# Will this change to a Trainium2 kernel pass its check?

The kernel runs 3 model parts in a row (bitnet, griffin, tinyllama) on the 8 cores of one Trainium2 chip. It is written with Tile and Bass and kept as a source tree under src/, which a build step joins into one file. The check builds it, runs it in the instruction-level simulator with the race detector on, and compares the outputs with a reference. The source before the change passes.

## The change

~~~diff
--- a/src/griffin/down.py
+++ b/src/griffin/down.py
@@ -15,13 +15,13 @@
     return ready
 def begin(f, g, w):
     with section(f, "griffin_down_begin") as s:
-        feed(f, g, w, ((0, 0), (1, 0), (0, 1)))
-        s.finish(f.pe, f.pe.at, w.wmd0, w.wmd1, *g.hidG0, g.hidG1[0], f.banks[0], f.banks[4])
+        feed(f, g, w, ((0, 0), (1, 0)))
+        s.finish(f.pe, f.pe.at, w.wmd0, w.wmd1, g.hidG0[0], g.hidG1[0], f.banks[0], f.banks[4])
 def run(f, g, w, t):
     nc, ys, outs = f.nc, (g.yy0, g.yy1), (f.banks[0][:, :256], f.banks[4][:, :256])
     with section(f, "griffin_down") as s:
-        ready = feed(f, g, w, ((2, 0), (1, 1), (3, 0), (2, 1), (3, 1)))
-        s.finish(f.pe, f.pe.at, w.wmd1, w.wmd2, w.wmd3, g.hidG1[1], *g.hidG2, *g.hidG3)
+        ready = feed(f, g, w, ((0, 1), (2, 0), (1, 1), (3, 0), (2, 1), (3, 1)))
+        s.finish(f.pe, f.pe.at, w.wmd0, w.wmd1, w.wmd2, w.wmd3, g.hidG0[1], g.hidG1[1], *g.hidG2, *g.hidG3)
         for i, y in enumerate(ys):
             nc.vector.wait_ge(f.pe.sem, ready[i])
             n = f.dve.up(nc.vector.tensor_tensor(out=y[:], in0=outs[i], in1=g.x1[:, i, :], op=OP.add))
--- a/src/schedule.py
+++ b/src/schedule.py
@@ -98,13 +98,13 @@
     back = f.place("bitnet_back", hand_back.PLAN)
     own, shared = hand_back.landings(f)
     with gather(f, spreads=[g.uG0, g.uG1], home=[own[:], shared[:]]) as wire:
-        f.stream.load("behind_x0", griffin_loads.out(f, w) + hidden[:1], behind=g.xG1)
+        f.stream.load("behind_x0", griffin_loads.out(f, w), behind=g.xG1)
         branches.run(f, g, w)
         hand_back.turn(f, b, back)
         exchange(wire, (g.uG0, g.uG1), (g.u0, g.u1), home=[(lambda r: own[r], back.own[:]), (lambda r: shared[r], back.shared[:])])
     warm.wait(f, "u", 16)
     with gather(f, spreads=[g.mG0, g.mG1, g.zG0, g.zG1, g.stats], hops=2) as wire:
-        f.stream.load("behind_u", hidden[1:3], behind=g.uG1)
+        f.stream.load("behind_u", hidden[:3], behind=g.uG1)
         gates.run(f, g, w)
         exchange(wire, (g.mG0, g.mG1), (g.m0, g.m1))
         f.ids.read(f.nc.scalar)
~~~

## Review

The change moves one hidden load from behind_x0 to behind_u and one feed pair from begin to run. What does src/schedule.py hold around those loads, and where do begin and run of the down projection stand?

~~~text
$ cat -n src/schedule.py | sed -n '60,139p'
60	        exchange_heads(wire, mixed[:2], mine[:2])
61	        down.clear_repeats(f, w)
62	        attend.last_softmaxes(f, m)
63	        f.ids.read(f.nc.tensor)
64	        attend.last_values(f, m, 2)
65	        attend.last_values(f, m, 3)
66	        mix_out.early(f, m, w, 0)
67	        mix_out.early(f, m, w, 1)
68	        exchange_heads(wire, mixed[2:], mine[2:])
69	        f.stream.load("behind_mix3", hidden[4:], behind=[m.mixG3])
70	        lift.turn_own(f, m)
71	        mix_out.early(f, m, w, 2)
72	        mix_out.last(f, m, b, w)
73	        exchange(wire, (b.zG0, b.zG1, b.zG2), (b.z0, b.z1, b.z2), row=(b.stats, b.row))
74	    f.stream.load("behind_z", lower + griffin_loads.branches(f, gw), behind=b.zG2[:1])
75	    warm.wait(f, "z", 10)
76	    with gather(f, spreads=[b.hidG0, b.hidG1, b.hidG2, (b.remG, b.remG), g.xG0, g.xG1, g.stats], hops=2) as wire:
77	        gate_up.run(f, b, w)
78	        pieces = [Piece(landing, hid[:]) for landing, hid in ((b.hidG0, b.hid0), (b.hidG1, b.hid1), (b.hidG2, b.hid2))]
79	        pieces.append(Piece((b.remG, b.remG), b.rem[:64, :], place=lambda t, r: t[64 * (r % 2) : 64 * (r % 2) + 64, r // 2]))
80	        wire.hops(pieces, STAGGERED)
81	        prepare.run(f, g)
82	        warm.wait(f, "hid", 8)
83	        f.stream.load("behind_hid", griffin_loads.gate_r(f, gw) + griffin_loads.gate_i(f, gw), behind=[b.remG])
84	        down.run(f, b, w, g)
85	        exchange(wire, (g.xG0, g.xG1), (g.z0, g.z1), row=(g.stats, g.row))
86	def exchange_heads(wire, landings, mixes):
87	    pieces = [Piece((t, t), mix[:], place=lambda t, r: t[:, r], senders=GROUPS) for t, mix in zip(landings, mixes)]
88	    wire.hops(pieces, [(hop, i) for hop in (1, 2) for i in range(len(pieces))])
89	def exchange(wire, landings, sources, row=None, home=()):
90	    pieces = [Piece(landing, source[:]) for landing, source in zip(landings, sources)]
91	    if row:
92	        pieces.append(Piece(row[0], row[1][:1, :], place=lambda t, r: t[r % 4 : r % 4 + 1]))
93	    wire.hops(pieces, [(hop, i) for hop in (1, 2) for i in range(len(pieces))], home)
94	def griffin(f, b, g, w, e, t, tw):
95	    k, _ = tiny_loads.past(f, e)
96	    hidden = griffin_loads.hidden(f, w)
97	    warm.wait(f, "x0", 10, bank=6)
98	    back = f.place("bitnet_back", hand_back.PLAN)
99	    own, shared = hand_back.landings(f)
100	    with gather(f, spreads=[g.uG0, g.uG1], home=[own[:], shared[:]]) as wire:
101	        f.stream.load("behind_x0", griffin_loads.out(f, w) + hidden[:1], behind=g.xG1)
102	        branches.run(f, g, w)
103	        hand_back.turn(f, b, back)
104	        exchange(wire, (g.uG0, g.uG1), (g.u0, g.u1), home=[(lambda r: own[r], back.own[:]), (lambda r: shared[r], back.shared[:])])
105	    warm.wait(f, "u", 16)
106	    with gather(f, spreads=[g.mG0, g.mG1, g.zG0, g.zG1, g.stats], hops=2) as wire:
107	        f.stream.load("behind_u", hidden[1:3], behind=g.uG1)
108	        gates.run(f, g, w)
109	        exchange(wire, (g.mG0, g.mG1), (g.m0, g.m1))
110	        f.ids.read(f.nc.scalar)
111	        warm.wait(f, "m", 40)
112	        f.stream.load("behind_m", hidden[3:], behind=g.mG1)
113	        griffin_mix_out.run(f, g, w, (b.y0, b.y1))
114	        exchange(wire, (g.zG0, g.zG1), (g.zb0, g.zb1), row=(g.stats, g.row))
115	    warm.wait(f, "z1", 8)
116	    landings = (g.hidG0, g.hidG1, g.hidG2, g.hidG3)
117	    back, last = f.place("griffin_back", griffin_back.PLAN), griffin_back.landing(f)
118	    with gather(f, spreads=[*landings, t.xG, e.stats], home=[last[:]], hops=2) as wire:
119	        f.stream.load("behind_z1", [k] + griffin_loads.down(f, w) + tiny_loads.queries(f, tw)[:1], behind=g.zG1[:1])
120	        griffin_gate_up.run(f, g, w)
121	        wire.hops([Piece(landing, hid[:]) for landing, hid in zip(landings, (g.hid0, g.hid1, g.hid2, g.hid3))], STAGGERED)
122	        griffin_down.begin(f, g, w)
123	        tiny_prepare.rotation(f, t)
124	        tiny_prepare.turn_keys(f, e, (0, 1, 2, 3), (1, 2, 3, 5))
125	        f.stream.load("behind_hid2", tiny_loads.keys_values(f, tw) + tiny_loads.queries(f, tw)[1:], behind=g.hidG3)
126	        griffin_down.run(f, g, w, e)
127	        griffin_back.turn(f, g, back)
128	        exchange(wire, (t.xG,), (e.z,), row=(e.stats, e.row), home=[(lambda r: last[r], back.own[:])])
129	    residual.turn(f, g, e)
130	    tiny_prepare.turn_keys(f, e, (4, 5, 6, 7, 8, 9, 10, 11), (5, 6, 7, 1, 2, 5, 6, 7))
131	    return own, shared, last
132	def tinyllama(f, e, t, w, own, shared, last):
133	    t = t.__class__({**vars(t), **vars(e)})
134	    f.stream.load("behind_x3", tiny_loads.past(f, e)[1:] + tiny_loads.out(f, w), behind=t.xG)
135	    with gather(f, sends=[t.mixG[:], t.yG[:LAST]]) as wire:
136	        qkv.run(f, t, w)
137	        tiny_attend.run(f, t)
138	        wire.send(t.mixG[:], t.mix[:], "R p j b -> S p j R b")
139	        hand_back.store(f, own, shared)
~~~

The source shows hidden[:1] at line 101 behind g.xG1 and hidden[1:3] at line 107 behind g.uG1, with begin at line 122 and run at 126. What does the whole of down.py show about feed, the banks and the finish calls?

~~~text
$ cat -n src/griffin/down.py | sed -n '1,50p'
1	from concourse import mybir
2	from src.common.lines import section
3	from src.common.norm import squares_row
4	from src.common.vectors import col
5	from src.griffin.config import TOKENS
6	from src.griffin.feed import half
7	from src.tinyllama.config import TOKENS as NEXT
8	ACT, OP = mybir.ActivationFunctionType, mybir.AluOpType
9	def feed(f, g, w, steps):
10	    landed, weights, ready = (g.hidG0, g.hidG1, g.hidG2, g.hidG3), (w.wmd0, w.wmd1, w.wmd2, w.wmd3), [0, 0]
11	    for piece, side in steps:
12	        for i in (0, 1):
13	            output = (f.banks[4 * i][:, :256], weights, i)
14	            ready[i] = f.pe.up(half(f, output, landed, piece, side, first=piece == side == 0, last=piece == 3 and side == 1))
15	    return ready
16	def begin(f, g, w):
17	    with section(f, "griffin_down_begin") as s:
18	        feed(f, g, w, ((0, 0), (1, 0), (0, 1)))
19	        s.finish(f.pe, f.pe.at, w.wmd0, w.wmd1, *g.hidG0, g.hidG1[0], f.banks[0], f.banks[4])
20	def run(f, g, w, t):
21	    nc, ys, outs = f.nc, (g.yy0, g.yy1), (f.banks[0][:, :256], f.banks[4][:, :256])
22	    with section(f, "griffin_down") as s:
23	        ready = feed(f, g, w, ((2, 0), (1, 1), (3, 0), (2, 1), (3, 1)))
24	        s.finish(f.pe, f.pe.at, w.wmd1, w.wmd2, w.wmd3, g.hidG1[1], *g.hidG2, *g.hidG3)
25	        for i, y in enumerate(ys):
26	            nc.vector.wait_ge(f.pe.sem, ready[i])
27	            n = f.dve.up(nc.vector.tensor_tensor(out=y[:], in0=outs[i], in1=g.x1[:, i, :], op=OP.add))
28	            s.finish(f.dve, n, f.banks[4 * i], g.x1, y)
29	            nc.scalar.wait_ge(f.dve.sem, n)
30	            f.act.up(nc.scalar.activation(out=t.z[:, i, :], in_=y[:, TOKENS - NEXT :], func=ACT.Copy, scale=col(f, "tinyllama_g_a", i)))
31	        s.finish(f.act, f.act.at, t.z)
32	        squares_row(f, s, [[(0, t.sq[:, i, :], y[:, TOKENS - NEXT :]) for i, y in enumerate(ys)]], t.row, NEXT, f.banks[5], [t.sq])
33	        s.finish(f.act, f.act.at, *ys, f.vectors.cols)
~~~

hidG0[1] is finished at down.py line 19 before the change. What are the loads hidden, out and down, and what pieces does each list hold?

~~~text
$ cat -n src/griffin/loads.py | sed -n '1,50p'
1	from src.common.stream import near_far
2	def piece(f, t, name, j, count):
3	    return near_far(f, t, f.ins[name], lambda rows: rows.rearrange("(r j p) c -> j p r c", j=count, p=128)[j])
4	def pieces(f, tensors, name):
5	    return [piece(f, t, name, j, len(tensors)) for j, t in enumerate(tensors)]
6	def narrow_pieces(f, tensors, name):
7	    loads = []
8	    for j, t in enumerate(tensors):
9	        parts = []
10	        for at in range(0, t.shape[2], 256):
11	            view = lambda rows: rows.rearrange("(r j p) c -> j p r c", j=len(tensors), p=128)[j]
12	            parts += near_far(f, t, f.ins[name], view, slice(at, at + 256), slice(at, at + 256))[1]
13	        loads.append((t, parts))
14	    return loads
15	def branches(f, w):
16	    u, y = pieces(f, (w.wu0, w.wu1), "griffin_w_u"), pieces(f, (w.wy0, w.wy1), "griffin_w_y")
17	    return [u[0], y[0], u[1], y[1]]
18	def gate_r(f, w):
19	    return pieces(f, (w.wr0, w.wr1), "griffin_w_r")
20	def gate_i(f, w):
21	    return pieces(f, (w.wi0, w.wi1), "griffin_w_i")
22	def out(f, w):
23	    return pieces(f, (w.wo0, w.wo1), "griffin_w_o")
24	def hidden(f, w):
25	    g, u = narrow_pieces(f, (w.wmg0, w.wmg1), "griffin_w_mgate"), narrow_pieces(f, (w.wmu0, w.wmu1), "griffin_w_mup")
26	    return [g[0], u[0], g[1], u[1]]
27	def down(f, w):
28	    return pieces(f, (w.wmd0, w.wmd1, w.wmd2, w.wmd3), "griffin_w_mdown")
~~~

loads.py lines 24 to 26 order hidden as wmg0, wmu0, wmg1, wmu1, so the first of them, wmg0, is moved; its line 1 names src/common/stream.py. How does a load wait, and on which ring and count does each transfer rise?

~~~text
$ cat -n src/common/stream.py | sed -n '1,60p'
1	from concourse import bass
2	from src.common.lines import Line, section
3	RING = 8
4	SHARE = 16384
5	def near_far(f, t, src, view, cols=slice(None), out=slice(None)):
6	    half, parts = src.shape[0] // 2, []
7	    for other in (False, True):
8	        rows = src[bass.ds(f.ids.die(f.nc.sync, other) * half, half), cols]
9	        n = t.shape[1] // 2
10	        parts.append((t[:, n * other : n * (other + 1), out], view(rows)))
11	    return (t, parts)
12	class Stream:
13	    def __init__(self, f):
14	        self.f = f
15	        self.ring = [Line(f.tc, f"load{i}") for i in range(RING)]
16	        self.turn = 0
17	        self.fine = False
18	    def issue(self, s, loads, after=None, engine=None):
19	        landed = []
20	        engine = engine or self.f.nc.sync
21	        if after and loads:
22	            engine.wait_ge(after[0].sem, after[1])
23	        for tensor, parts in loads:
24	            line = self.ring[self.turn % RING]
25	            self.turn += 1
26	            if line.at:
27	                engine.wait_ge(line.sem, line.at)
28	            for out, src in (piece for part in parts for piece in self.pieces(*part)):
29	                line.up(engine.dma_start(out=out, in_=src), 16)
30	            s.finish(line, line.at, tensor)
31	            landed.append((line, line.at))
32	        return landed
33	    def pieces(self, out, src):
34	        if not self.fine or len(out.shape) != 3 or out.shape[0] < 64:
35	            return [(out, src)]
36	        step = max(1, SHARE // (out.shape[0] // 16 * out.shape[2] * 2))
37	        spans = [slice(k, min(k + step, out.shape[1])) for k in range(0, out.shape[1], step)]
38	        return [(out[:, span], src[:, span]) for span in spans]
39	    def load(self, name, loads, engine=None, behind=()):
40	        with section(self.f, name) as s:
41	            if behind:
42	                sp = self.f.nc.sync
43	                sp.keepalive_nop([sp.lower_ap(t[:]) for t in behind])
44	            self.issue(s, loads, engine=engine)
45	            if behind:
46	                s.finish(self.ring[(self.turn - 1) % RING], self.ring[(self.turn - 1) % RING].at, *behind)
~~~

stream.py line 2 takes Line and section from lines.py. What do a finish and the end of a section do with the tensors named in them?

~~~text
$ cat -n src/common/lines.py | sed -n '1,60p'
1	from contextlib import contextmanager
2	class Line:
3	    def __init__(self, tc, name):
4	        self.sem, self.at = tc.alloc_semaphore(name), 0
5	    def up(self, inst, by=1):
6	        inst.then_inc(self.sem, by)
7	        self.at += by
8	        return self.at
9	class Section:
10	    def __init__(self):
11	        self.done = {}
12	    def finish(self, line, value, *tensors):
13	        self.done.setdefault((line.sem, value), []).extend(t[:] for t in tensors)
14	@contextmanager
15	def section(f, name):
16	    lines = f.engines + f.stream.ring
17	    for line in lines:
18	        line.at = 0
19	    s = Section()
20	    with f.tc.tile_critical(name=name, done=s.done):
21	        yield s
22	        for line in lines:
23	            if line.at:
24	                s.done.setdefault((line.sem, line.at), [])
~~~

The moved load fills wmg0, and narrow pieces of it may be read by the gate and up projection. Where is wmg0 placed, loaded and read, and which other tensors have placement lines?

~~~text
$ grep -rnE 'wm[gud]|hid[0-3G%]|hid\{|"hid|wo[01]?\b|griffin_down|griffin_gate_up' src/griffin
src/griffin/down.py:10:    landed, weights, ready = (g.hidG0, g.hidG1, g.hidG2, g.hidG3), (w.wmd0, w.wmd1, w.wmd2, w.wmd3), [0, 0]
src/griffin/down.py:17:    with section(f, "griffin_down_begin") as s:
src/griffin/down.py:19:        s.finish(f.pe, f.pe.at, w.wmd0, w.wmd1, *g.hidG0, g.hidG1[0], f.banks[0], f.banks[4])
src/griffin/down.py:22:    with section(f, "griffin_down") as s:
src/griffin/down.py:24:        s.finish(f.pe, f.pe.at, w.wmd1, w.wmd2, w.wmd3, g.hidG1[1], *g.hidG2, *g.hidG3)
src/griffin/mix_out.py:9:    with section(f, "griffin_wo") as s:
src/griffin/mix_out.py:11:        outputs, landed = [(out, (w.wo0, w.wo1), i) for i, out in enumerate(outs)], (g.mG0, g.mG1)
src/griffin/mix_out.py:14:        s.finish(f.pe, f.pe.at, w.wo0, w.wo1, *flat(landed))
src/griffin/plan.py:41:    PLAN[f"hid{_j}"] = ("work", (2048, 2560, 3072, 0)[_j], [128, 256])
src/griffin/plan.py:42:    PLAN.update(landing(f"hidG{_j}", "wide", 4096 * _j, [128, 4, 256]))
src/griffin/plan.py:48:    "wo": ("stem", 8192, 2, 256),
src/griffin/plan.py:49:    "wmg": ("front", 0, 2, 512),
src/griffin/plan.py:50:    "wmu": ("front", 16384, 2, 512),
src/griffin/plan.py:51:    "wmd": ("side", 0, 4, 256),
src/griffin/loads.py:23:    return pieces(f, (w.wo0, w.wo1), "griffin_w_o")
src/griffin/loads.py:25:    g, u = narrow_pieces(f, (w.wmg0, w.wmg1), "griffin_w_mgate"), narrow_pieces(f, (w.wmu0, w.wmu1), "griffin_w_mup")
src/griffin/loads.py:28:    return pieces(f, (w.wmd0, w.wmd1, w.wmd2, w.wmd3), "griffin_w_mdown")
src/griffin/gate_up.py:13:        outputs, landed = [(outs[j], ((w.wmg0, w.wmg1), (w.wmu0, w.wmu1))[j // 4], j % 4) for j in range(8)], (g.zG0, g.zG1)
src/griffin/gate_up.py:27:        s.finish(f.pe, ready, w.wmg0, w.wmu0, w.wmg1, w.wmu1, *flat(landed))
src/griffin/gate_up.py:33:    out = (g.hid0, g.hid1, g.hid2, g.hid3)[i]
~~~

stream.py line 43 puts an SP reader on the tiles behind, and lines 24 to 28 rotate eight ring lines; lines.py line 20 hands finish to tile_critical. Which matmuls and waits does half in griffin/feed.py emit for one piece and side?

~~~text
$ cat -n src/griffin/feed.py | sed -n '1,50p'
1	def half(f, output, landed, piece, far, first=False, last=False):
2	    out, weights, chunk = output
3	    for r in range(4):
4	        lhsT = weights[piece][:, 4 * far + r, 128 * chunk : 128 * (chunk + 1)]
5	        inst = f.nc.tensor.matmul(out, lhsT=lhsT, rhs=landed[piece][far][:, r, :], start=first and r == 0, stop=last and r == 3)
6	    return inst
7	def near(f, outputs, landed, let_out=None):
8	    for piece in range(len(landed)):
9	        for i, output in enumerate(outputs):
10	            inst = half(f, output, landed, piece, 0, first=piece == 0)
11	            if let_out and piece == i == 0:
12	                let_out(inst)
13	def far(f, output, landed):
14	    for piece in range(len(landed)):
15	        inst = half(f, output, landed, piece, 1, last=piece == len(landed) - 1)
16	    return f.pe.up(inst)
17	def flat(landed):
18	    return [t for pair in landed for t in pair]
~~~

The grep put wmg at front 0 to 16384, wmd in side, and hidG in wide at plan.py lines 41 to 51. What else lies in front and wide in the griffin plan?

~~~text
$ cat -n src/griffin/plan.py | sed -n '1,70p'
1	from src.common.arena import F32, landing
2	PLAN = {
3	    "diag": ("fix", 3200, [128, 2, 4, 128]),
4	    **landing("stats", "last", 16384, [4, 256], F32),
5	    "soft": ("fix", 5248, [128, 2], F32),
6	    "half_r": ("fix", 5280, [128, 2], F32),
7	    "half_i": ("fix", 5312, [128, 2], F32),
8	    "bsum": ("fix", 5344, [128, 2], F32),
9	    "row": ("last", 18432, [1, 256], F32),
10	    "tmp": ("fix", 5376, [128, 2], F32),
11	    "z0": ("work", 4864, [128, 256]),
12	    "z1": ("work", 5376, [128, 256]),
13	    "sq": ("work", 3840, [128, 2, 256]),
14	    "rbc": ("work", 5888, [128, 256], F32),
15	    "p": ("work", 6912, [128, 2, 260]),
16	    "u0": ("work", 7968, [128, 256]),
17	    "u1": ("work", 8480, [128, 256]),
18	    "side": ("work", 8992, [128, 2, 256]),
19	    "m0": ("work", 0, [128, 256]),
20	    "m1": ("work", 512, [128, 256]),
21	    "zb0": ("work", 1024, [128, 256]),
22	    "zb1": ("work", 1536, [128, 256]),
23	    "x1": ("work", 11840, [128, 2, 256], F32),
24	    "branch": ("tail", 15360, [128, 2, 256], F32),
25	    "keep": ("tail", 15360, [128, 2, 256], F32),
26	    "rest": ("tail", 17408, [128, 2, 256], F32),
27	    "open": ("tail", 19456, [128, 2, 256], F32),
28	    "feed": ("wide", 16384, [128, 2, 256], F32),
29	    "trail": ("wide", 18432, [128, 2, 256], F32),
30	    "yy0": ("work", 4864, [128, 256]),
31	    "yy1": ("work", 5376, [128, 256]),
32	}
33	for _j in (0, 1):
34	    PLAN.update(landing(f"xG{_j}", "pair", 4096 * _j, [128, 4, 256]))
35	    PLAN.update(landing(f"uG{_j}", "pair", 8192 + 4096 * _j, [128, 4, 256]))
36	    PLAN.update(landing(f"mG{_j}", "wide", 4096 * _j, [128, 4, 256]))
37	    PLAN.update(landing(f"zG{_j}", "pair", 4096 * _j, [128, 4, 256]))
38	    for _i, _n in enumerate(("t", "gel", "v")):
39	        PLAN[f"{_n}{_j}"] = ("tail", 15360 + 1024 * (3 * _j + _i), [128, 256], F32)
40	for _j in range(4):
41	    PLAN[f"hid{_j}"] = ("work", (2048, 2560, 3072, 0)[_j], [128, 256])
42	    PLAN.update(landing(f"hidG{_j}", "wide", 4096 * _j, [128, 4, 256]))
43	WEIGHTS = {
44	    "wu": ("last", 0, 2, 256),
45	    "wy": ("last", 8192, 2, 256),
46	    "wr": ("stem", 19968, 2, 256),
47	    "wi": ("stem", 0, 2, 256),
48	    "wo": ("stem", 8192, 2, 256),
49	    "wmg": ("front", 0, 2, 512),
50	    "wmu": ("front", 16384, 2, 512),
51	    "wmd": ("side", 0, 4, 256),
52	}
53	WEIGHTS = {f"{n}{j}": (zone, at + 16 * cols * j, [128, 8, cols]) for n, (zone, at, count, cols) in WEIGHTS.items() for j in range(count)}
~~~

wmg0 starts at front 0 on plan.py line 49, and its load now comes later. Which other tensors of src are placed in front, and at which offsets?

~~~text
$ grep -rnE '"front"|"wide"' src
src/griffin/plan.py:28:    "feed": ("wide", 16384, [128, 2, 256], F32),
src/griffin/plan.py:29:    "trail": ("wide", 18432, [128, 2, 256], F32),
src/griffin/plan.py:36:    PLAN.update(landing(f"mG{_j}", "wide", 4096 * _j, [128, 4, 256]))
src/griffin/plan.py:42:    PLAN.update(landing(f"hidG{_j}", "wide", 4096 * _j, [128, 4, 256]))
src/griffin/plan.py:49:    "wmg": ("front", 0, 2, 512),
src/griffin/plan.py:50:    "wmu": ("front", 16384, 2, 512),
src/schedule.py:31:    m, b, w = f.place("front", FRONT), f.place("back", BACK), f.place("bitnet_w", WEIGHTS)
src/common/arena.py:7:    "front": 32768,
src/common/arena.py:9:    "wide": 21120,
src/tinyllama/plan.py:11:    "x": ("front", 14176, [64, 256]),
src/tinyllama/plan.py:15:    "mixG": ("front", 1536, [128, 4, 8, 24]),
src/tinyllama/plan.py:16:    "yG": ("front", 3072, [64, 8, 256]),
src/tinyllama/plan.py:17:    "rbc": ("front", 7168, [128, 24], F32),
src/tinyllama/plan.py:18:    "qn": ("front", 7264, [128, 4, 24]),
src/tinyllama/plan.py:19:    "kvn": ("front", 7456, [128, 24]),
src/tinyllama/plan.py:20:    "q": ("front", 7520, [128, 6, 96]),
src/tinyllama/plan.py:21:    "k2": ("front", 8672, [128, 24]),
src/tinyllama/plan.py:22:    "v2": ("front", 8736, [24, 2, 64]),
src/tinyllama/plan.py:23:    "p0": ("front", 8992, [128, 664]),
src/tinyllama/plan.py:24:    "p1": ("front", 10336, [128, 664]),
src/tinyllama/plan.py:25:    "pT": ("front", 11680, [128, 5, 192]),
src/tinyllama/plan.py:26:    "pTn": ("front", 13600, [24, 192]),
src/tinyllama/plan.py:27:    "mix": ("front", 13984, [128, 4, 24]),
src/tinyllama/plan.py:28:    "y": ("front", 14688, [64, 256]),
src/tinyllama/plan.py:29:    "part": ("front", 15200, [128, 8], F32),
src/tinyllama/plan.py:30:    "peak": ("front", 15232, [128, 2], F32),
src/tinyllama/plan.py:31:    "total": ("front", 15264, [128, 2], F32),
src/tinyllama/plan.py:32:    "inv": ("front", 15296, [128, 2], F32),
src/tinyllama/plan.py:33:    "rot": ("front", 15360, [128, 128]),
src/tinyllama/plan.py:39:    "wo": ("front", 24576, [128, 16, 256]),
src/bitnet/plan.py:30:    FRONT[f"mixG{_h}"] = ("wide", 5120 * _h, [128, 5, 320])
src/bitnet/plan.py:47:    "remG": ("wide", 15360, [128, 4, 320]),
src/bitnet/plan.py:51:    BACK.update(landing(f"hidG{_j}", "wide", 5120 * _j, [128, 4, 320]))
src/bitnet/plan.py:56:    "wkv0": ("front", 0, [128, 10, 256]),
src/bitnet/plan.py:57:    "wkv1": ("front", 5120, [128, 10, 256]),
src/bitnet/plan.py:67:    WEIGHTS[f"wq{_i}"] = ("front", 10240 + 5120 * _i, [128, 5, 512])
~~~

A write traced between begin and run on bytes of wmd0 (side 0) or hidG0 far (wide) that run still reads would destroy them. Hazards to decide: that overlap, the bank 0 and 4 sums held over turn_keys, ring counts, and wmg0 after uG1. What does the TinyLlama plan place in side, front and elsewhere?

~~~text
$ cat -n src/tinyllama/plan.py | sed -n '1,60p'
1	from src.common.arena import F32, landing
2	EARLY = {
3	    **landing("stats", "fix", 5408, [4, 48], F32),
4	    "row": ("last", 19648, [1, 48], F32),
5	    "z": ("fix", 5792, [128, 2, 48]),
6	    "mask": ("fix", 5984, [128, 2, 24]),
7	    "sq": ("last", 19456, [128, 2, 48]),
8	    "k": ("deep", 0, [128, 24, 320]),
9	    "v": ("deep", 15360, [128, 5, 24, 64]),
10	    "kT": ("tail", 0, [128, 12, 640]),
11	    "x": ("front", 14176, [64, 256]),
12	}
13	LATE = {
14	    **landing("xG", "stem", 16384, [128, 4, 2, 48]),
15	    "mixG": ("front", 1536, [128, 4, 8, 24]),
16	    "yG": ("front", 3072, [64, 8, 256]),
17	    "rbc": ("front", 7168, [128, 24], F32),
18	    "qn": ("front", 7264, [128, 4, 24]),
19	    "kvn": ("front", 7456, [128, 24]),
20	    "q": ("front", 7520, [128, 6, 96]),
21	    "k2": ("front", 8672, [128, 24]),
22	    "v2": ("front", 8736, [24, 2, 64]),
23	    "p0": ("front", 8992, [128, 664]),
24	    "p1": ("front", 10336, [128, 664]),
25	    "pT": ("front", 11680, [128, 5, 192]),
26	    "pTn": ("front", 13600, [24, 192]),
27	    "mix": ("front", 13984, [128, 4, 24]),
28	    "y": ("front", 14688, [64, 256]),
29	    "part": ("front", 15200, [128, 8], F32),
30	    "peak": ("front", 15232, [128, 2], F32),
31	    "total": ("front", 15264, [128, 2], F32),
32	    "inv": ("front", 15296, [128, 2], F32),
33	    "rot": ("front", 15360, [128, 128]),
34	}
35	WEIGHTS = {
36	    "wq0": ("last", 0, [128, 8, 512]),
37	    "wq1": ("last", 8192, [128, 8, 512]),
38	    "wkv": ("deep", 30720, [128, 16, 128]),
39	    "wo": ("front", 24576, [128, 16, 256]),
40	}
~~~

In the change hidG0 far moves to run, while rotation and turn_keys stand between begin and run. Which exact writes do their bodies make, and can any reach the bytes of wmd0, hidG0 far or banks 0 and 4?

~~~text
$ cat -n src/tinyllama/prepare.py | sed -n '16,50p'
16	            n = f.pool.up(nc.gpsimd.affine_select(out=view, in_=view, pattern=[[8, 24]], compare_op=OP.is_ge, fill=FAR, base=7 - base, channel_multiplier=-1))
17	        s.finish(f.pool, n, t.mask)
18	def rotation(f, t):
19	    nc = f.nc
20	    cos, sin = col(f, "tinyllama_cos"), col(f, "tinyllama_sin")
21	    rot, eye = (x[:].rearrange("p (b h e) -> p b h e", b=2, h=2) for x in (t.rot, f.consts.ident))
22	    with section(f, "tinyllama_rotation") as s:
23	        f.dve.up(nc.vector.memset(t.q[:], 0.0))
24	        f.dve.up(nc.vector.memset(t.total[:], 1.0))
25	        f.dve.up(nc.vector.tensor_scalar(out=rot[:, :, 1, :], in0=eye[:, :, 0, :], scalar1=sin, scalar2=None, op0=OP.mult))
26	        n = f.dve.up(nc.vector.tensor_scalar(out=rot[:, :, 0, :], in0=eye[:, :, 1, :], scalar1=sin, scalar2=-1.0, op0=OP.mult, op1=OP.mult))
27	        nc.vector.wait_ge(f.dve.sem, n)
28	        n = f.dve.up(nc.vector.scalar_tensor_tensor(out=t.rot[:], in0=f.consts.ident[:], scalar=cos, in1=t.rot[:], op0=OP.mult, op1=OP.add))
29	        s.finish(f.dve, n, t.rot, t.q, t.total, f.consts.ident, f.vectors.cols)
30	def turn_keys(f, t, pairs, banks):
31	    nc, freed = f.nc, {}
32	    with section(f, f"tinyllama_keys{pairs[0]}") as s:
33	        for i, (pair, bank) in enumerate(zip(pairs, banks)):
34	            if bank in freed:
35	                nc.tensor.wait_ge(*freed[bank])
36	            view = narrow(f.banks[bank], 640)
37	            for j in range(5):
38	                for b in (0, 1):
39	                    inst = nc.tensor.transpose(view[64 * b : 64 * b + 64, 128 * j : 128 * (j + 1)], t.k[:, 2 * pair + b, 64 * j : 64 * (j + 1)], f.consts.ident[:])
40	            n = f.pe.up(inst)
41	            if i % 2:
42	                nc.vector.wait_ge(f.pe.sem, n)
43	                line, at = f.dve, f.dve.up(nc.vector.tensor_copy(out=t.kT[:, pair, :], in_=view))
44	            else:
45	                nc.scalar.wait_ge(f.pe.sem, n)
46	                line, at = f.act, f.act.up(nc.scalar.copy(out=t.kT[:, pair, :], in_=view))
47	            freed[bank] = (line.sem, at)
48	            s.finish(line, at, t.kT, f.banks[bank])
49	        s.finish(f.pe, n, t.k, f.consts.ident)
~~~

schedule.py lines 119, 125 and 134 pass loads named past, queries, keys_values and out. Which TinyLlama tensors do these loads fill between begin and run?

~~~text
$ cat -n src/tinyllama/loads.py | sed -n '1,40p'
1	from concourse import bass
2	from src.common.stream import near_far
3	def past(f, t):
4	    k, v = f.ins["tinyllama_k_past"][:, 0], f.ins["tinyllama_v_past"][:, 0]
5	    slots = v.rearrange("b (p j) e -> j p b e", j=5)
6	    return [(t.k, [(t.k[:], k.rearrange("b (p j) e -> p b (j e)", j=5))]), (t.v, [(t.v[:, j], slots[j]) for j in range(5)])]
7	def keys_values(f, w):
8	    parts = []
9	    for i, name in enumerate(("tinyllama_w_k", "tinyllama_w_v")):
10	        parts += near_far(f, w.wkv, f.ins[name], chunks, out=slice(64 * i, 64 * i + 64))[1]
11	    return [(w.wkv, parts)]
12	def queries(f, w):
13	    src, loads = f.ins["tinyllama_w_q"], []
14	    for other, t in enumerate((w.wq0, w.wq1)):
15	        rows = src[bass.ds(f.ids.die(f.nc.sync, bool(other)) * 1024, 1024), :]
16	        loads.append((t, [(t[:], chunks(rows))]))
17	    return loads
18	def chunks(rows):
19	    return rows.rearrange("(k p) c -> p k c", p=128)
20	def out(f, w):
21	    return [(w.wo, [(w.wo[:], f.ins["tinyllama_w_o"][:, :].rearrange("(k p) c -> p k c", p=128))])]
~~~

No TinyLlama tensor lies in side or wide, turn_keys at schedule.py line 124 takes banks 1, 2, 3 and 5, and wkv and wq lie in deep and last, so those lines show no overlap with wmd0 or hidG0. The hidden load, the banks and the finish lists have been compared. Does the check on the changed kernel agree?

## Verdict

1. The change moves the wmg0 load from behind xG1 to behind uG1, and half (0, 1) of the down projection from begin to run.
2. wmg0: the load order wo0, wo1, wmg0, wmu0, wmg1 stays, so stream.py lines 24 to 27 give the same ring lines. xG1 finishes at the wo1 line, after the SP read of line 43 in program order. gate_up.py names wmg0 at lines 13 and 27, in a run that schedule.py calls later, at line 120. The plans show no tenant of front 0 to 8192 between schedule.py lines 101 and 107.
3. Lists: begin reads wmd0, wmd1, hidG0[0], hidG1[0]; run reads wmd0 to wmd3 and the remaining landings. The new finish calls name these, that of begin also banks 0 and 4, and f.pe.at follows the last half, so no tile is freed early. PE counts restart per section, and ready uses run's own counts.
4. Sums: the order of halves over both sections is unchanged. first still occurs in begin, last in run. turn_keys at schedule.py line 124 uses banks 1, 2, 3 and 5, not 0 or 4.
5. Longer lives weigh most: between the sections, rotation writes front, kT lies in tail, wkv in deep and wq in last. wmd0 is in side, hidG0 in wide. No overlap was found.

Forecast: passes.

## The check

~~~text
tile_stack_bitnet_griffin_tinyllama.py: 44 modules, 1753 lines
Relative error of output 0 in the simulator: 6.139e-03
Relative error of output 1 in the simulator: 7.782e-03
Relative error of output 2 in the simulator: 7.733e-03
1 passed
~~~

## What the pass rests on

The check passed with errors between 6.139e-03 and 7.782e-03 in the three outputs, so it agrees with the review. The change makes wmd0 and hidG0[1] live past begin to run, while rotation is traced between them. If rot of src/tinyllama/plan.py line 33 lay on the far half of wmd0, would the check find its bytes in the matmuls of run?

The change rests on the buffer choice that keeps rot off wmd0. run now reads wmd0[:, 4:8], the bytes 2048 to 4095 of side, and is traced after rotation at schedule.py line 123, which writes rot. The edit puts rot at side 2048, 256 bytes long, over the first 128 columns of wmd0[:, 4]. At the edges of these sections Tile orders the two aliases, rot and wmd0, as traced: the writes of rot wait for begin's finish of wmd0, and run reads afterwards. Nothing restores the weights, so the first matmul of half (0, 1) should read bytes of rot through wmd0. The kernel before the change read that half already in begin.

~~~diff
--- a/src/tinyllama/plan.py
+++ b/src/tinyllama/plan.py
@@ -30,7 +30,7 @@
     "peak": ("front", 15232, [128, 2], F32),
     "total": ("front", 15264, [128, 2], F32),
     "inv": ("front", 15296, [128, 2], F32),
-    "rot": ("front", 15360, [128, 128]),
+    "rot": ("side", 2048, [128, 128]),
 }
 WEIGHTS = {
     "wq0": ("last", 0, [128, 8, 512]),
~~~

Bad read: the build likely succeeds, and the simulator should stop in section griffin_down at a PE matmul of half in griffin/feed.py, whose wmd0 operand should hold bytes last written through late_rot, likely reported as potentially conflicting.

~~~text
tile_stack_bitnet_griffin_tinyllama.py: 44 modules, 1753 lines
E   concourse.bass_interp.WorkerFailure: Worker process crashed during simulation: 1 (exit code 1), 2 (exit code 1), 3 (exit code 1), 5 (exit code 1), 7 (exit code 1), 8 (exit code 1)
E   Worker 1 raised RuntimeError: Attempt to read data for sbuf tensor timed_kernel/griffin_w_wmd0_269 (id: 182) accessed memory that's potentially conflicting with
E     - timed_kernel/late_rot_303 (debug: Some(OpDebugInfo(OpDebugInfoData { op_name: None, tensorizer_id: None, filename: Some("tile_stack_bitnet_griffin_tinyllama.py"), lineno: Some(37), bass_funcname: Some("common_arena__Arena.place"), kernel_name: Some("test_tile_stack_bitnet_griffin_tinyllama:timed_kernel"), 
E    [len(self.mem_ids) = 235]
E   caused by RuntimeError: in instruction I-22891: OpDebugInfo(OpDebugInfoData { op_name: None, tensorizer_id: None, filename: Some("tile_stack_bitnet_griffin_tinyllama.py"), lineno: Some(1067), bass_funcname: Some("griffin_feed__half"), kernel_name: Some("test_tile_stack_bitnet_griffin_tinyllama:timed_kernel"), 
E   (The other workers' errors are in this exception's `raised`, and on stderr.)
1 failed
~~~

## Why

In src/griffin/down.py the change moves half (0, 1) from begin to run, so run, traced after rotation in src/schedule.py, still reads wmd0 and hidG0[1]. The plans put wmd0 in side, hidG0 in wide, and rot, q and total, which rotation writes, in front; the check passed. With rot moved to side 2048, on the far half of wmd0, the run stopped at a matmul of half in src/griffin/feed.py: its read of wmd0 met bytes potentially conflicting with late_rot. This bears out the placement of rot; no run shows rot at side 2048 with half (0, 1) still in begin, and none isolates hidG0[1], the finish lists or the later wmg0 load. In these runs, the kernel held where rot lay apart from wmd0, and failed where rot lay on bytes of wmd0 that a matmul traced later read.

Read before the verdict: src/schedule.py:60-139, src/griffin/down.py:1-50, src/griffin/loads.py:1-50, src/common/stream.py:1-60, src/common/lines.py:1-60, src/griffin/feed.py:1-50, src/griffin/plan.py:1-70, src/tinyllama/plan.py:1-60, src/tinyllama/prepare.py:16-50, src/tinyllama/loads.py:1-40.
